# Will this change to a Trainium2 kernel pass its check?

The kernel runs 3 model parts in a row (whispd, granmoe, helium) on the 8 cores of one Trainium2 chip. It is written with Tile and Bass and kept as a source tree under src/, which a build step joins into one file. The check builds it, runs it in the instruction-level simulator with the race detector on, and compares the outputs with a reference. The source before the change passes.

## The change

~~~diff
--- a/src/common/stream.py
+++ b/src/common/stream.py
@@ -1,7 +1,7 @@
 RING = 8
 class Load:
-    def __init__(self, name, dst, src, after=(), ahead=RING):
-        self.name, self.dst, self.src, self.after, self.ahead = name, dst, src, after, ahead
+    def __init__(self, name, dst, src, after=()):
+        self.name, self.dst, self.src, self.after, self.ahead, self.gap = name, dst, src, after, RING, 0
 def slot(k, i):
     return k.sem(f"stream.{i % RING}")
 def complete(k, engine, i):
@@ -14,6 +14,8 @@
             if before >= 0:
                 complete(k, k.sp, before)
         k.sp.dma_start(out=load.dst, in_=load.src).then_inc(slot(k, i), 16)
+        for _ in range(load.gap):
+            k.sp.nop()
 def need(k, engine, index, name):
     complete(k, engine, index[name])
 
--- a/src/granmoe/experts.py
+++ b/src/granmoe/experts.py
@@ -55,11 +55,11 @@
     hidden(k, 0)
     for e in range(1, EXPERTS):
         products(k, e, ORDERS[e][:4], index)
-        if e < 3:
-            fold.matrix(k, e + 1, 0, index)
-        turned(k, e - 1)
-        if e < 3:
-            fold.matrix(k, e + 1, 1, index)
+        for m in (0, 1):
+            if m == 1:
+                turned(k, e - 1)
+            if e == 1:
+                fold.matrix(k, 3, m, index)
         products(k, e, ORDERS[e][4:], index)
         hidden(k, e)
         down(k, e - 1, index)
--- a/src/helium/loads.py
+++ b/src/helium/loads.py
@@ -1,5 +1,5 @@
 from src.common.stream import Load
-READ_OUT = (("kv.pv", 6),)
+READ_OUT = (("heads.pe", 2),)
 READ_OUT2 = (("cq.pe", 1), ("heads2.pe", 2))
 def vectors(k):
     t = k.t
--- a/src/pace.py
+++ b/src/pace.py
@@ -1,17 +1,11 @@
 STEPS = (
-    ("wco.0", 5, ()),
-    ("wco.3", 3, ()),
-    ("wup.0", 8, (("kv.vals", 6),)),
-    ("wu0.4", 3, ()),
-    ("wd0.2", 8, (("cross.mix_t", 1),)),
-    ("wu1.0", 3, ()),
-    ("wd1.0", 8, (("mlp.part", 2),)),
-    ("wd1.2", 8, (("hand.act", 1), ("hand.dve", 1))),
+    ("wco.0", 5, 3),
+    ("wg0.0", 5, 8),
+    ("k_cache.0", 8, 0),
 )
 def set(loads):
-    steps, ahead = {name: (n, after) for name, n, after in STEPS}, loads[0].ahead
+    steps, (ahead, gap) = {name: (n, gap) for name, n, gap in STEPS}, (loads[0].ahead, 0)
     for load in loads:
-        ahead, after = steps.pop(load.name, (ahead, ()))
-        load.ahead, load.after = ahead, (*after, *load.after)
+        load.ahead, load.gap = ahead, gap = steps.pop(load.name, (ahead, gap))
     assert not steps, steps
 
--- a/src/schedule.py
+++ b/src/schedule.py
@@ -119,6 +119,7 @@
     handover.scatter(k)
     fold.expert(k, 1, index)
     handover.emit(k)
+    fold.expert(k, 2, index)
 def granmoe(k, index):
     cache.zeros(k)
     exchange.blank_elsewhere(k, k.t.y0_rest, k.t.y1, k.t.y2)
~~~

## Review

The diff changes READ_OUT in src/helium/loads.py from kv.pv at 6 to heads.pe at 2. Which loads carry READ_OUT as their wait, and into which tiles do those loads write?

~~~text
$ cat -n src/helium/loads.py | sed -n '1,70p'
1	from src.common.stream import Load
2	READ_OUT = (("kv.pv", 6),)
3	READ_OUT2 = (("cq.pe", 1), ("heads2.pe", 2))
4	def vectors(k):
5	    t = k.t
6	    rows = [(t.hel_gain_in[:].rearrange("p (h c) -> p h c", h=2), k.ins["helium_g_a"].rearrange("(h p c) -> p h c", h=2, c=8))]
7	    for out, name in ((t.cos_in, "cos"), (t.sin_in, "sin")):
8	        src = k.ins["helium_" + name].rearrange("o i -> i o")
9	        rows += [(out[odd:128:2, :], src) for odd in (0, 1)]
10	    return rows
11	def caches(k):
12	    out = []
13	    for name in ("k", "v"):
14	        src, dst = k.ins[f"helium_{name}_past"].rearrange("b o s e -> s (b o) e"), getattr(k.t, name + "_cache")
15	        out += [Load(f"{name}_cache.{n}", dst[:, 8 * n : 8 * n + 8, :], src[:, 8 * n : 8 * n + 8, :], READ_OUT) for n in range(3)]
16	    return out
17	def weights(k):
18	    t, out = k.t, []
19	    for name, pieces in (("q", 4), ("k", 2), ("v", 2)):
20	        src = k.ins["helium_w_" + name].rearrange("(h p c) n -> p h c n", h=2, c=8)
21	        dst = getattr(t, f"w{name}_h")[:].rearrange("p (h c) n -> p h c n", h=2)
22	        n = 16 // pieces
23	        for i in range(pieces):
24	            h, c = divmod(n * i, 8)
25	            out.append(Load(f"w{name}_h.{i}", dst[:, h, c : c + n, :], src[:, h, c : c + n, :], READ_OUT))
26	    after, src = (*READ_OUT2, ("x2", 16)), k.ins["helium_w_o"].rearrange("(j p) n -> p j n", p=128)
27	    out += [Load(f"woh.{i}", t.woh[:, 4 * i : 4 * i + 4, :], src[:, 4 * i : 4 * i + 4, :], after) for i in range(4)]
28	    return out
~~~

READ_OUT guards k_cache.0 to 2, v_cache.0 to 2 and the wq_h, wk_h and wv_h pieces (lines 15 and 25). Where are these tiles placed, and where do the semaphores kv.pv and heads.pe and the other placements named by plan files appear?

~~~text
$ grep -rnE 'kv\.pv|heads\.pe|"heads"|k_cache|v_cache|w[qkv]_h|\bwoh\b|"kv\.|kv\.vals' src
src/pace.py:4:    ("wup.0", 8, (("kv.vals", 6),)),
src/schedule.py:74:    out_proj.gather(k, "heads", t.mix_t, t.mix_all, ("self.dve", 7))
src/schedule.py:76:    out_proj.project(k, "heads", index, "wo", t.mix_all)
src/schedule.py:96:    wait(k, k.pe, ("kv.keys", 12))
src/schedule.py:154:    sent = {"meet": 16, "heads": within, "kv.in0": 16, "kv.in1": 16, "heads2": within, "slices": within, "x2_in": 16, "x2": 16, "y1_in": 16, "mix_h": 16, "y1": 8}
src/whispd/cross_attn.py:17:        wait(k, k.pe, *(((("cq.act", 2), ("kv.keys", 8), ("consts.below", 12)), (("kv.keys", 12),), ())[j]))
src/whispd/cross_attn.py:19:            exchange.landed(k, k.pe, f"kv.in{j - 1}", 2 * exchange.EACH)
src/whispd/cross_attn.py:40:    wait(k, k.pe, ("cross.exp", u - 1) if u >= 2 else ("kv.vals", 6))
src/whispd/cross_kv.py:18:    wait(k, k.pe, ("kv.mem_t", i))
src/whispd/cross_kv.py:19:    turn(k.pe, [(k.pb[7][:, c * 128 : c * 128 + 128], t.mem[:, i, c:768:6]) for c in range(6)], t.ident).then_inc(k.sem("kv.turned"), 1)
src/whispd/cross_kv.py:22:    wait(k, k.act, ("kv.turned", i + 1), ("kv.pv", max(i - 1, 0)))
src/whispd/cross_kv.py:23:    k.act.copy(out=t.mem_t[:, i % 2], in_=k.pb[7][:, 0:768].rearrange("p (c r) -> p c r", c=6)).then_inc(k.sem("kv.mem_t"), 1)
src/whispd/cross_kv.py:29:    wait(k, k.pe, ("kv.keys", max(2 * i - 2, 0)), ("kv.mem_t", i + 1))
src/whispd/cross_kv.py:32:    last.then_inc(k.sem("kv.pk"), 1)
src/whispd/cross_kv.py:37:    wait(k, k.pe, ("kv.vals", max(i - 1, 0)), ("kv.mem_t", i + 1))
src/whispd/cross_kv.py:38:    chain(k.pe, k.ps[VALUES[i]][:, 0:192], [(mem_t[:, c, :], t.wcv[:, c, :]) for c in range(6)], opens=True).then_inc(k.sem("kv.pv"), 1)
src/whispd/cross_kv.py:40:    wait(k, k.dve, ("kv.pk", i + 1), ("bias.dve", 2))
src/whispd/cross_kv.py:41:    biases.keys_out(k, k.t.keys_c[0:E, i], k.ps[KEYS[i]], 0, 128, k.sem("kv.keys"))
src/whispd/cross_kv.py:43:    wait(k, k.act, ("kv.pv", i + 1))
src/whispd/cross_kv.py:45:    k.act.copy(out=values(k.t, i)[:, :, 0:E], in_=by_head).then_inc(k.sem("kv.vals"), 1)
src/whispd/cross_kv.py:48:    wait(k, k.pool, ("kv.keys", 2 * hi), ("kv.vals", hi))
src/whispd/cross_kv.py:50:    exchange.across_halves(k, f"kv.in{n}", [
src/whispd/mlp.py:28:    exchange.left(k, k.act, *((f"kv.in{n}", 2 * exchange.EACH) for n in (0, 1)))
src/whispd/out_proj.py:10:    wait(k, k.pe, ("vec.out", 32), ("consts.pool", 4), ("bias.dve", 3), ("kv.keys", 4))
src/whispd/norms.py:31:    wait(k, k.pe, ("kv.vals", 6))
src/whispd/norms.py:32:    prenorm.residual(k, "ln_c", residual(k, "heads"), _of(k, c.GAIN_C), _of(k, c.BIAS_C), 2, k.t.h_t[:, :, 0:96])
src/granmoe/experts.py:41:        exchange.left(k, k.dve, *((name, exchange.WITHIN) for name in ("slices", "heads", "heads2")))
src/helium/output.py:17:        need(k, k.pe, index, f"woh.{i}")
src/helium/output.py:20:        last = chain(k.pe, k.ps[6][:, B * m : B * m + B], [(t.woh[:, j, 128 * m : 128 * m + 128], t.mix_hall[:, j, :]) for j in range(16)])
src/helium/plan.py:6:    ("wq_h", [128, 16, 256], BF16),
src/helium/plan.py:7:    ("wk_h", [128, 16, 128], BF16),
src/helium/plan.py:8:    ("wv_h", [128, 16, 128], BF16),
src/helium/plan.py:9:    ("k_cache", [128, 24, 128], BF16),
src/helium/plan.py:10:    ("v_cache", [128, 24, 128], BF16),
src/helium/plan.py:11:    ("woh", [128, 16, 256], BF16),
src/helium/cache.py:29:    need(k, k.pe, index, f"k_cache.{n}")
src/helium/cache.py:30:    turn(k.pe, [(bank[:, E * i : E * i + E], t.k_cache[:, GROUP * n + i, :]) for i in range(GROUP)], t.ident).then_inc(k.sem("cache.turned"), 1)
src/helium/loads.py:2:READ_OUT = (("kv.pv", 6),)
src/helium/loads.py:27:    out += [Load(f"woh.{i}", t.woh[:, 4 * i : 4 * i + 4, :], src[:, 4 * i : 4 * i + 4, :], after) for i in range(4)]
src/helium/attend.py:43:        need(k, k.pe, index, f"v_cache.{n}")
(45 lines in all)
~~~

The k, v and weight tiles stand in src/helium/plan.py lines 6 to 10; kv.pv counts the value products, heads.pe is built in out_proj from the name heads. What base does that plan use, and what is the order of the tiles?

~~~text
$ cat -n src/helium/plan.py | sed -n '1,50p'
1	from src.common.arena import lay
2	from src.common.kinds import BF16, F32
3	from src.granmoe import plan as before
4	from src.whispd import plan as whispd
5	STREAM, _ = lay("stream", 0, [
6	    ("wq_h", [128, 16, 256], BF16),
7	    ("wk_h", [128, 16, 128], BF16),
8	    ("wv_h", [128, 16, 128], BF16),
9	    ("k_cache", [128, 24, 128], BF16),
10	    ("v_cache", [128, 24, 128], BF16),
11	    ("woh", [128, 16, 256], BF16),
12	    ("keys_t", [128, 24, 130], BF16),
13	    ("q_sparse", [128, 1560], BF16),
14	    ("x2_in", [24, 1024], BF16),
15	    ("x2", [24, 1024], BF16),
16	    ("mix_ht", [128, 2, 24], BF16),
17	    ("mix_hall", [128, 16, 24], BF16),
18	    ("y_t", [128, 2, 24], BF16),
19	    ("y_own", [24, 256], BF16),
20	    ("y2", [24, 8, 256], BF16),
21	])
22	CONSTS, _ = lay("consts", before.CONSTS_END, [
23	    ("hel_gain_in", [128, 16], BF16),
24	    ("hel_gain", [128, 16], F32),
25	    ("cos_in", [128, 1], BF16),
26	    ("sin_in", [128, 1], BF16),
27	    ("turn_by", [128, 4], F32),
28	    ("turned_cos", [128, 128], BF16),
29	    ("turn_all", [128, 128], BF16),
30	])
31	LOW, LOW_END = lay("state", before.LOW_END, [
32	    ("h_h", [128, 16, 24], BF16),
33	    ("squares", [128, 192], BF16),
34	    ("hel_rstd", [128, 24], F32),
35	    ("qk_t", [128, 72], BF16),
36	    ("v_t", [128, 24], BF16),
37	    ("v_new", [24, 128], BF16),
38	    ("hel_max", [64, 1], F32),
39	    ("hel_sum", [64, 1], F32),
40	    ("weights", [64, 129], F32),
41	    ("shares", [64, 129], BF16),
42	    ("shares_t", [128, 24, 2], BF16),
43	    ("newest", [64, 24], BF16),
44	    ("newest_t", [24, 24, 2], BF16),
45	    ("ones_all", [128, 128], BF16),
46	])
47	assert LOW_END <= whispd.AT["keys_c"]
48	PLACES = STREAM + CONSTS + LOW
~~~

The grep shows t.mem, t.mem_t and t.wcv read in cross_kv lines 19 to 38. Where are the plans of the kernel placed, including those tiles, and which names lie around them?

~~~text
$ grep -rnE 'BF16\)|F32\)|plan|PLAN|base|offset|FP8' src
src/main.py:3:from src.common import plan as shared
src/main.py:6:from src.granmoe import plan as granmoe_plan
src/main.py:8:from src.helium import plan as helium_plan
src/main.py:10:from src.whispd import plan as whispd_plan
src/main.py:17:        k = Context(tc, ins, psum, shared.PLACES + whispd_plan.PLACES + granmoe_plan.PLACES + helium_plan.PLACES)
src/common/arena.py:23:        tensor = nc.alloc_sbuf_tensor_at(name, list(shape), dtype, offset=FIRST + REGIONS[region][0] + at)
src/common/arena.py:27:    wide = psum[:, :].bitcast(BF16)
src/common/arena.py:34:        nc.psum_tensor("banks", [128, 8 * 512], F32),
src/common/consts.py:26:        pool.affine_select(out=out, in_=out, compare_op=op, fill=fill, base=0, pattern=[[-sign, n]], channel_multiplier=sign).then_inc(k.sem("consts.pool"), 1)
src/common/plan.py:4:    ("ident", [128, 128], BF16),
src/common/plan.py:5:    ("seat", [97, 96], BF16),
src/common/plan.py:6:    ("ones", [1, 192], BF16),
src/common/plan.py:7:    ("quarter", [1, 96], BF16),
src/common/plan.py:8:    ("mask", [96, 288], BF16),
src/common/plan.py:9:    ("mask_t", [96, 3, 96], BF16),
src/common/plan.py:10:    ("fold24", [96, 24], BF16),
src/common/plan.py:11:    ("fold16", [128, 16], BF16),
src/common/plan.py:12:    ("fold3", [24, 3], BF16),
src/common/plan.py:13:    ("batch", [64, 24], BF16),
src/common/plan.py:14:    ("ones_col", [128, 1], BF16),
src/whispd/plan.py:1:from src.common import plan as shared
src/whispd/plan.py:5:    ("wq", [128, 6, 192], BF16),
src/whispd/plan.py:6:    ("wk", [128, 6, 192], BF16),
src/whispd/plan.py:7:    ("wv", [128, 6, 192], BF16),
src/whispd/plan.py:8:    ("mem", [128, 6, 768], BF16),
src/whispd/plan.py:9:    ("wck", [128, 6, 192], BF16),
src/whispd/plan.py:10:    ("wcv", [128, 6, 192], BF16),
src/whispd/plan.py:11:    ("wo", [128, 6, 768], BF16),
src/whispd/plan.py:12:    ("wcq", [128, 6, 192], BF16),
src/whispd/plan.py:13:    ("wco", [128, 6, 768], BF16),
src/whispd/plan.py:14:    ("wup", [128, 6, 768], BF16),
src/whispd/plan.py:15:    ("wdown", [128, 6, 768], BF16),
src/whispd/plan.py:18:    ("rows", [1, 3456], BF16),
src/whispd/plan.py:19:    ("gains_in", [128, 36], BF16),
src/whispd/plan.py:20:    ("gains", [128, 36], F32),
src/whispd/plan.py:21:    ("k_bias", [128, 2, 3], F32),
src/whispd/plan.py:22:    ("v_bias", [128, 2, 192], BF16),
src/whispd/plan.py:25:    ("x", [97, 2, 768], BF16),
src/whispd/plan.py:26:    ("xn", [96, 2, 768], BF16),
src/whispd/plan.py:27:    ("h_t", [128, 6, 192], BF16),
(134 lines in all)
~~~

The semaphore heads.pe comes from out_proj called with the name heads at src/schedule.py lines 74 to 76. At which instructions does it count, and which tiles have been read by then?

~~~text
$ cat -n src/whispd/out_proj.py | sed -n '1,60p'
1	from src.common import exchange
2	from src.common.kinds import ds
3	from src.common.matmul import chain, row
4	from src.common.order import wait
5	from src.common.stream import need
6	from src.whispd.config import B_CO, ROWS
7	HALVES = ((0, 0, 512), (1, 512, 768))
8	def seed_x(k, index):
9	    need(k, k.pe, index, "x")
10	    wait(k, k.pe, ("vec.out", 32), ("consts.pool", 4), ("bias.dve", 3), ("kv.keys", 4))
11	    x = k.t.x[:].rearrange("q p d -> q (p d)")
12	    for bank, lo, hi in HALVES:
13	        chain(k.pe, k.ps[bank][0:ROWS, 0 : hi - lo], [(k.t.seat[:], x[:, ds(k.at.pe_half + lo, hi - lo)])], opens=True)
14	def seed_bias(k):
15	    wait(k, k.pe, ("vec.mlp", 80), ("ln_c.dve", 5), ("ln_c.act", 3))
16	    for bank, lo, hi in HALVES:
17	        row(k.pe, k.ps[bank][0:ROWS, 0 : hi - lo], k.t.ones[0:1, 0:96], k.t.rows[0:1, B_CO + lo : B_CO + hi])
18	def gather(k, name, src, out, after):
19	    wait(k, k.pool, after)
20	    exchange.within_half(k, name, lambda g, member: (out[32 * g : 32 * g + 32].rearrange("p j q -> p (j q)"), src[:]))
21	def project(k, name, index, weights, mixed):
22	    w = getattr(k.t, weights)
23	    for i in range(6):
24	        need(k, k.pe, index, f"{weights}.{i}")
25	    exchange.landed(k, k.pe, name, exchange.WITHIN)
26	    for bank, lo, hi in HALVES:
27	        chain(k.pe, k.ps[bank][0:ROWS, 0 : hi - lo], [(mixed[:, j, :], w[:, j, lo:hi]) for j in range(6)]).then_inc(k.sem(name + ".pe"), 1)
28	def residual(k, name):
29	    return [(k.ps[bank][0:ROWS, 0 : hi - lo], lo, [(name + ".pe", bank + 1)]) for bank, lo, hi in HALVES]
~~~

project at out_proj lines 26 to 27 counts heads.pe once per half, so 2 follows the last read of wo. In bytes per partition, k_cache 16384 to 22528 overlaps wck and wcv (16128 to 20736) and wo (20736 to 29952). Hazards: a load over wcv or mem before value products end, lost pace waits, pacing nops, tiles used early by fold.expert 2. Does project come after the value products on PE?

~~~text
$ cat -n src/schedule.py | sed -n '36,114p'
36	    vectors.fetch(k, k.pool, "granmoe", granmoe_loads.vectors(k))
37	    vectors.fetch(k, k.pool, "helium", helium_loads.vectors(k))
38	def whispd(k, index):
39	    self_attention(k, index)
40	    cross_attention(k, index)
41	    feed_forward(k, index)
42	def self_attention(k, index):
43	    t = k.t
44	    wait(k, k.pe, ("consts.pool", 1), ("consts.dve", 2))
45	    warm.spin(k, 30, bank=3)
46	    norms.statistics(k, index)
47	    norms.normalize(k)
48	    cross_kv.turned(k, 0, index)
49	    cross_kv.lifted(k, 0)
50	    norms.first_gains(k)
51	    qkv.seed(k)
52	    biases.keys(k)
53	    norms.turn_in(k)
54	    cross_kv.product_keys(k, 0, index)
55	    cross_kv.keys_copied(k, 0)
56	    consts.below_keys(k, 3, 8)
57	    cross_kv.product_values(k, 0, index)
58	    cross_kv.values_copied(k, 0)
59	    qkv.queries(k, index)
60	    qkv.keys(k, index)
61	    cross_kv.turned(k, 1, index)
62	    cross_kv.lifted(k, 1)
63	    self_attn.scores(k)
64	    self_attn.maxima(k)
65	    consts.below_keys(k, 8, 12)
66	    qkv.values(k, index)
67	    self_attn.rows(k)
68	    biases.values(k)
69	    self_attn.shift(k)
70	    self_attn.mix(k)
71	    cross_kv.product_keys(k, 1, index)
72	    self_attn.turned(k)
73	    cross_kv.keys_copied(k, 1)
74	    out_proj.gather(k, "heads", t.mix_t, t.mix_all, ("self.dve", 7))
75	    source_tiles(k, index)
76	    out_proj.project(k, "heads", index, "wo", t.mix_all)
77	def source_tiles(k, index):
78	    for i in range(1, 6):
79	        if i < 5:
80	            cross_kv.turned(k, i + 1, index)
81	            cross_kv.lifted(k, i + 1)
82	        if i > 1:
83	            cross_kv.product_keys(k, i, index)
84	            cross_kv.keys_copied(k, i)
85	        cross_kv.product_values(k, i, index)
86	        cross_kv.values_copied(k, i)
87	        if i == 2:
88	            out_proj.seed_x(k, index)
89	        if i == 3:
90	            cross_kv.piece(k, 0)
91	            cross_q.seed(k)
92	            norms.other_gains(k)
93	    cross_kv.piece(k, 1)
94	def cross_attention(k, index):
95	    t = k.t
96	    wait(k, k.pe, ("kv.keys", 12))
97	    warm.spin(k, 24, bank=6)
98	    norms.before_cross(k)
99	    cross_q.emit(k, index)
100	    warm.spin(k, 8, bank=6)
101	    cross_attn.emit(k, lambda: out_proj.seed_bias(k))
102	    cross_attn.finish(k)
103	    out_proj.gather(k, "heads2", t.mix_t2, t.mix_all2, ("cross.mix_t", 1))
104	    mlp.seed(k)
105	    warm.spin(k, 36, bank=3)
106	    granmoe_tokens.gain(k)
107	    fold.expert(k, 0, index)
108	    consts.emit_folds(k)
109	    cache.rotation(k)
110	    out_proj.project(k, "heads2", index, "wco", t.mix_all2)
111	def feed_forward(k, index):
112	    warm.spin(k, NORM, bank=3)
113	    norms.before_mlp(k)
114	    tables.gelu(k)
~~~

The whispd tiles wck, wcv and wo share the stream region with the helium tiles. How does the changed stream code issue loads, and what holds the queue ahead of each load, seen from line 1 of the file in the diff?

~~~text
$ cat -n src/schedule.py | sed -n '114,185p'
114	    tables.gelu(k)
115	    mlp.up(k, index)
116	    mlp.quarter(k)
117	    tables.logs(k)
118	    mlp.down(k, index)
119	    handover.scatter(k)
120	    fold.expert(k, 1, index)
121	    handover.emit(k)
122	def granmoe(k, index):
123	    cache.zeros(k)
124	    exchange.blank_elsewhere(k, k.t.y0_rest, k.t.y1, k.t.y2)
125	    granmoe_tokens.turned(k)
126	    granmoe_tokens.factor(k)
127	    tables.silu(k)
128	    granmoe_tokens.eighth(k)
129	    experts.emit(k, index)
130	    combine.part(k)
131	def helium(k, index):
132	    tables.logs(k)
133	    combine.scatter_helium(k)
134	    cache.keys(k, 0, index)
135	    cache.keys(k, 1, index)
136	    combine.gather_helium(k)
137	    cache.keys(k, 2, index)
138	    warm.spin(k, 16, bank=4)
139	    helium_tokens.emit(k)
140	    combine.scattered(k)
141	    helium_qkv.project(k, index)
142	    helium_qkv.rotate(k)
143	    attend.scores(k)
144	    attend.soft(k)
145	    attend.turned(k)
146	    attend.mix(k, index)
147	    combine.output(k)
148	    output.residual(k)
149	    warm.spin(k, 12, bank=7)
150	    output.emit(k, index)
151	def settle(k):
152	    exchange.landed(k, k.pool, "meet")
153	    within = exchange.WITHIN
154	    sent = {"meet": 16, "heads": within, "kv.in0": 16, "kv.in1": 16, "heads2": within, "slices": within, "x2_in": 16, "x2": 16, "y1_in": 16, "mix_h": 16, "y1": 8}
155	    exchange.left(k, k.pool, *sent.items())
156	    exchange.left_by_some(k, "y0", 2 * within, handover.READERS)
157	    exchange.left_by_some(k, "y0_rest", 8, handover.OTHERS)
158	    exchange.at_root(k, ("y0_rest", 24), ("y1", 64))
159	    exchange.left(k, k.pool, ("y2", 8))
160	    exchange.at_root(k, ("y2", 64))
~~~

Beyond the value products, the diff moves the folds: fold.expert for 2 and fold.matrix for 3. Which lines in src/granmoe define the fold, its waits, its scratch tiles and banks, and the loads with their after waits?

~~~text
$ grep -rnE . src/granmoe/fold.py
1:from src.common.kinds import ADD, FN, MUL
2:from src.common.order import wait
3:from src.common.stream import need
4:from src.granmoe.loads import block
5:REPEAT = 6
6:def matrix(k, e, m, index):
7:    t, w = k.t, ("wg", "wu")[m]
8:    rows = getattr(t, f"{w}{e}")
9:    need(k, k.act, index, f"{w}{e}.{block(REPEAT)}")
10:    need(k, k.dve, index, f"{w}{e}.{block(0)}")
11:    for c in (0, 1):
12:        n = 4 * e + 2 * m + c
13:        gain = lambda slot: t.moe_gain[:, slot : slot + 1]
14:        wait(k, k.act, ("moe.fd", max(n - 1, 0)), ("moe.gain", 1))
15:        k.act.activation(out=t.repeat[:, n % 2, :], in_=rows[:, REPEAT + c, :], func=FN.Copy, scale=gain(REPEAT + c)).then_inc(k.sem("moe.fa"), 1)
16:        wait(k, k.dve, ("moe.fa", n + 1), ("moe.gain", 1))
17:        k.dve.scalar_tensor_tensor(out=rows[:, c, :], in0=rows[:, c, :], scalar=gain(c), in1=t.repeat[:, n % 2, :], op0=MUL, op1=ADD).then_inc(k.sem("moe.fd"), 1)
18:def expert(k, e, index):
19:    for m in (0, 1):
20:        matrix(k, e, m, index)
~~~

schedule.py lines 54 to 76 put the product_values calls on PE before the project of heads, so PE order covers kv.pv; the stream code remains unread. fold.py lines 9 to 17 need wg and wu loads on ACT and DVE. Which waits do the loads of experts 2 and 3 carry, and could fold.expert 2 at line 122 of the changed schedule.py block them?

~~~text
$ cat -n src/granmoe/loads.py | sed -n '1,70p'
1	from src.common.stream import Load
2	from src.granmoe.config import BLOCKS, EXPERTS
3	def vectors(k):
4	    gain = k.ins["granmoe_g_m"]
5	    rows = [(k.t.moe_gain_in[:, s : s + n], gain[f : f + 128 * n].rearrange("(p c) -> p c", c=n)) for s, f, n in BLOCKS]
6	    return rows + [(k.t.gates[:], k.ins["granmoe_gates"][:, :])]
7	def block(slot):
8	    return slot // 2 * 2
9	def weights(k):
10	    out = []
11	    for e in range(EXPERTS):
12	        for short, name in (("wg", "gate"), ("wu", "up")):
13	            src, dst = k.ins["granmoe_w_" + name], getattr(k.t, f"{short}{e}")
14	            for s, f, n in BLOCKS:
15	                rows = src[e, f : f + 128 * n, :].rearrange("(p c) n -> p c n", c=n)
16	                out += [Load(f"{short}{e}.{s + c}", dst[:, s + c : s + c + 2, :], rows[:, c : c + 2, :]) for c in range(0, n, 2)]
17	        rows, dst = k.ins["granmoe_w_down"][e].rearrange("(p c) n -> p c n", c=4), getattr(k.t, f"wd{e}")
18	        out += [Load(f"wd{e}.{c}", dst[:, c, :], rows[:, c, :]) for c in range(4)]
19	    return out
~~~

Granmoe loads carry no after of their own (loads.py lines 16 and 18), so the queue order decides whether fold.expert 2 blocks. Open: queue order, placement of wg2 and wu2, moe.fd counts. How do products at the changed hunk of src/granmoe/experts.py wait for moe.fd, and who else counts on ACT and DVE there?

~~~text
$ cat -n src/granmoe/experts.py | sed -n '1,75p'
1	from src.common import exchange
2	from src.common.kinds import FN, MUL
3	from src.common.matmul import chain
4	from src.common.order import wait
5	from src.common.stream import need
6	from src.common.transpose import turn
7	from src.granmoe import fold, tokens
8	from src.granmoe.config import EXPERTS
9	from src.granmoe.loads import block
10	ORDERS = (tokens.ORDER, *((2, 3, 4, 5, 0, 1),) * (EXPERTS - 1))
11	def products(k, e, slots, index):
12	    t, ring, order = k.t, e % 2, ORDERS[e]
13	    seen = {(w, block(slot)) for w in ("wg", "wu") for slot in order[: order.index(slots[0])]}
14	    for slot in slots:
15	        if e == 0:
16	            wait(k, k.pe, ("mlp.act", 2), ("mlp.part", 2))
17	            tokens.ready(k, k.pe, slot)
18	        if slot == 0:
19	            wait(k, k.pe, ("moe.fd", 4 * e + 4))
20	        for w, bank, done, used in (("wg", 4, "moe.g", "moe.silu"), ("wu", 6, "moe.u", "moe.hid")):
21	            if slot == order[0] and e >= 2:
22	                wait(k, k.pe, (used, e - 1))
23	            if (w, block(slot)) not in seen:
24	                need(k, k.pe, index, f"{w}{e}.{block(slot)}")
25	                seen.add((w, block(slot)))
26	            last = k.pe.matmul(k.ps[bank + ring][:, :], lhsT=t.h_m[:, slot, :], rhs=getattr(t, f"{w}{e}")[:, slot, :], start=slot == order[0], stop=slot == order[-1], skip_group_check=True)
27	            if slot == order[-1]:
28	                last.then_inc(k.sem(done), 1)
29	def hidden(k, e):
30	    t, ring = k.t, e % 2
31	    wait(k, k.act, ("moe.g", e + 1), ("moe.hid", max(e - 1, 0)), ("moe.rs", 2))
32	    k.act.activation(out=t.silu[:, ring, :], in_=k.ps[4 + ring][:, :], func=FN.Silu, scale=t.moe_rstd[:, 0:1]).then_inc(k.sem("moe.silu"), 1)
33	    wait(k, k.dve, ("moe.u", e + 1), ("moe.silu", e + 1), ("moe.t", max(e - 1, 0)), ("moe.gated", 1))
34	    k.dve.scalar_tensor_tensor(out=t.hidden[:, ring, :], in0=k.ps[6 + ring][:, :], scalar=t.gated[:, e : e + 1], in1=t.silu[:, ring, :], op0=MUL, op1=MUL).then_inc(k.sem("moe.hid"), 1)
35	def turned(k, e):
36	    t, ring = k.t, e % 2
37	    wait(k, k.pe, ("moe.hid", e + 1), ("moe.hid_t", max(e - 1, 0)))
38	    turn(k.pe, [(k.pb[2 + ring][:, 128 * c : 128 * c + 128], t.hidden[:, ring, c:512:4]) for c in range(4)], t.ident).then_inc(k.sem("moe.t"), 1)
39	    wait(k, k.dve, ("moe.t", e + 1))
40	    if e == 0:
41	        exchange.left(k, k.dve, *((name, exchange.WITHIN) for name in ("slices", "heads", "heads2")))
42	    k.dve.tensor_copy(out=t.hidden_t[:, ring], in_=k.pb[2 + ring][:, 0:512].rearrange("f (c t) -> f c t", c=4)).then_inc(k.sem("moe.hid_t"), 1)
43	def down(k, e, index):
44	    t = k.t
45	    wait(k, k.pe, ("moe.hid_t", e + 1))
46	    for n in (0, 1):
47	        for c in range(4):
48	            if n == 0:
49	                need(k, k.pe, index, f"wd{e}.{c}")
50	            last = chain(k.pe, k.ps[n][:, :], [(t.hidden_t[:, e % 2, c, :], getattr(t, f"wd{e}")[:, c, 512 * n : 512 * n + 512])], opens=e == 0 and c == 0)
51	        if e == EXPERTS - 1:
52	            last.then_inc(k.sem("moe.y"), 1)
53	def emit(k, index):
54	    products(k, 0, ORDERS[0], index)
55	    hidden(k, 0)
56	    for e in range(1, EXPERTS):
57	        products(k, e, ORDERS[e][:4], index)
58	        if e < 3:
59	            fold.matrix(k, e + 1, 0, index)
60	        turned(k, e - 1)
61	        if e < 3:
62	            fold.matrix(k, e + 1, 1, index)
63	        products(k, e, ORDERS[e][4:], index)
64	        hidden(k, e)
65	        down(k, e - 1, index)
66	    turned(k, EXPERTS - 1)
67	    down(k, EXPERTS - 1, index)
~~~

experts.py line 19 awaits moe.fd at 4e+4, and the diff keeps the order fold 2 then fold 3, so the counts match. Open are placement and queue order: at which offsets lie the granmoe weights, the lay regions, the load order and the stream waits?

~~~text
$ grep -rnE 'lay\(|REGIONS =|^ *"(const|stream|state|low|weights|experts|gran)[a-z]*": |[("]w[gud]\{?[0-9e]|"repeat"|"hidden"|loads\.(weights|caches)|stream\.(emit|start|Load)|before = |load\.after|pace\.set|\("(kv|mlp|cross|mix|mem|act|up)[a-z_]*", \[|^ *for .*load' src
src/pace.py:5:    ("wu0.4", 3, ()),
src/pace.py:6:    ("wd0.2", 8, (("cross.mix_t", 1),)),
src/pace.py:7:    ("wu1.0", 3, ()),
src/pace.py:8:    ("wd1.0", 8, (("mlp.part", 2),)),
src/pace.py:9:    ("wd1.2", 8, (("hand.act", 1), ("hand.dve", 1))),
src/pace.py:13:    for load in loads:
src/pace.py:15:        load.ahead, load.after = ahead, (*after, *load.after)
src/schedule.py:14:    every = loads.weights(k) + granmoe_loads.weights(k) + helium_loads.caches(k) + helium_loads.weights(k)
src/schedule.py:15:    pace.set(every)
src/common/arena.py:6:REGIONS = {}
src/common/arena.py:12:def lay(region, start, rows):
src/common/stream.py:10:    for i, load in list(enumerate(loads))[first:end]:
src/common/stream.py:11:        for name, count in load.after:
src/common/stream.py:13:        for before in sorted({i - load.ahead, i - RING}):
src/common/plan.py:3:PLACES, END = lay("consts", 0, [
src/whispd/plan.py:4:STREAM, _ = lay("stream", 0, [
src/whispd/plan.py:8:    ("mem", [128, 6, 768], BF16),
src/whispd/plan.py:17:CONSTS, CONSTS_END = lay("consts", shared.END, [
src/whispd/plan.py:24:STATE, STATE_END = lay("state", 0, [
src/whispd/plan.py:39:    ("mixed", [96, 192], BF16),
src/whispd/plan.py:40:    ("mix_t", [32, 576], BF16),
src/whispd/plan.py:41:    ("mix_all", [128, 6, 96], BF16),
src/whispd/plan.py:45:    ("mem_t", [128, 2, 6, 128], BF16),
src/whispd/plan.py:52:OVER_X, _ = lay("state", AT["x"], [("probs_c", [128, 3, 12, 96], BF16)])
src/whispd/plan.py:53:OVER_PROBS, _ = lay("state", AT["x"], [("quarter_x", [96, 768], F32)])
src/whispd/plan.py:54:OVER_KEYS, _ = lay("state", AT["keys_c"], [
src/whispd/plan.py:58:OWN, OVER_END = lay("state", AT["keys_c"] + 7680, [("own", [24, 768], BF16)])
src/whispd/plan.py:61:OVER_MEM, _ = lay("state", AT["mem_t"] + 1536, [("y0_rest", [64, 768], BF16)])
src/granmoe/experts.py:49:                need(k, k.pe, index, f"wd{e}.{c}")
src/granmoe/experts.py:50:            last = chain(k.pe, k.ps[n][:, :], [(t.hidden_t[:, e % 2, c, :], getattr(t, f"wd{e}")[:, c, 512 * n : 512 * n + 512])], opens=e == 0 and c == 0)
src/granmoe/plan.py:4:EXPERTS, _ = lay("experts", 0, [(f"{n}{e}", [128, 4, 1024] if n == "wd" else [128, 8, 512], BF16) for e in range(4) for n in ("wg", "wu", "wd")])
src/granmoe/plan.py:5:CONSTS, CONSTS_END = lay("consts", before.CONSTS_END, [
src/granmoe/plan.py:14:LOW, LOW_END = lay("state", 0, [
src/granmoe/plan.py:18:    ("hidden", [128, 2, 512], BF16),
src/granmoe/plan.py:22:HIGH, HIGH_END = lay("state", before.AT["keys_c"], [
src/granmoe/plan.py:28:FAR, FAR_END = lay("state", before.AT["values_c"], [
src/granmoe/plan.py:34:FOLD, _ = lay("state", before.STATE_END, [("repeat", [128, 2, 512], BF16)])
src/granmoe/loads.py:17:        rows, dst = k.ins["granmoe_w_down"][e].rearrange("(p c) n -> p c n", c=4), getattr(k.t, f"wd{e}")
src/granmoe/loads.py:18:        out += [Load(f"wd{e}.{c}", dst[:, c, :], rows[:, c, :]) for c in range(4)]
src/helium/plan.py:5:STREAM, _ = lay("stream", 0, [
(44 lines in all)
~~~

granmoe/plan.py line 4 puts the expert weights in the region experts, line 34 puts repeat at STATE_END, and schedule.py line 14 orders whispd, granmoe, caches, helium. Still open are the SP queue, the dropped ahead argument and nop. Who passes ahead to Load, who uses nop or the SP engine, and where are the loads issued?

~~~text
$ grep -rnE 'ahead|nop\(|k\.sp\b|[^.]Load\(|stream\.(load|run|feed|issue|emit|start|put|go|push)|every|stream import|"(moe\.hid|moe\.fa|moe\.fd|hand\.act|hand\.dve)"' src
src/pace.py:9:    ("wd1.2", 8, (("hand.act", 1), ("hand.dve", 1))),
src/pace.py:12:    steps, ahead = {name: (n, after) for name, n, after in STEPS}, loads[0].ahead
src/pace.py:14:        ahead, after = steps.pop(load.name, (ahead, ()))
src/pace.py:15:        load.ahead, load.after = ahead, (*after, *load.after)
src/schedule.py:14:    every = loads.weights(k) + granmoe_loads.weights(k) + helium_loads.caches(k) + helium_loads.weights(k)
src/schedule.py:15:    pace.set(every)
src/schedule.py:16:    index = {load.name: i for i, load in enumerate(every)}
src/schedule.py:17:    enter(k, every)
src/schedule.py:22:def enter(k, every):
src/schedule.py:23:    stream.issue(k, every, 0, 1)
src/schedule.py:24:    vectors.fetch(k, k.sp, "gain", loads.group(k, "gain"))
src/schedule.py:25:    stream.issue(k, every, 1)
src/common/stream.py:3:    def __init__(self, name, dst, src, after=(), ahead=RING):
src/common/stream.py:4:        self.name, self.dst, self.src, self.after, self.ahead = name, dst, src, after, ahead
src/common/stream.py:12:            k.sp.wait_ge(k.sem(name), count)
src/common/stream.py:13:        for before in sorted({i - load.ahead, i - RING}):
src/common/stream.py:15:                complete(k, k.sp, before)
src/common/stream.py:16:        k.sp.dma_start(out=load.dst, in_=load.src).then_inc(slot(k, i), 16)
src/whispd/cross_q.py:5:from src.common.stream import need
src/whispd/cross_kv.py:4:from src.common.stream import need
src/whispd/handover.py:30:    k.act.copy(out=t.own[:, 0:512], in_=k.ps[2][0:OWN, :]).then_inc(k.sem("hand.act"), 1)
src/whispd/handover.py:32:    k.dve.tensor_copy(out=t.own[:, 512:768], in_=k.ps[3][0:OWN, 0:256]).then_inc(k.sem("hand.dve"), 1)
src/whispd/handover.py:33:    wait(k, k.pool, ("hand.act", 1), ("hand.dve", 1))
src/whispd/mlp.py:6:from src.common.stream import need
src/whispd/out_proj.py:5:from src.common.stream import need
src/whispd/loads.py:1:from src.common.stream import Load
src/whispd/loads.py:24:    return [Load(f"{dst}.{i}", w[:, n * i : n * i + n, :], src[:, n * i : n * i + n, :]) for i in range(pieces)]
src/whispd/loads.py:27:    mem = [Load(f"mem.{a}", k.t.mem[:, a:b, :], mem[:, a:b, :]) for a, b in ((0, 1), (1, 3), (3, 6))]
src/whispd/loads.py:29:    down = [Load(f"wdown.{m}", k.t.wdown[:, m, :], down[:, m, :]) for m in range(6)]
src/whispd/loads.py:31:        Load("x", k.t.x[0:96], k.ins["whispd_x"].rearrange("(p r) d -> r p d", p=2)),
src/whispd/qkv.py:5:from src.common.stream import need
src/whispd/norms.py:3:from src.common.stream import need
src/granmoe/tokens.py:16:    wait(k, k.pe, ("hand.act", 1), ("hand.dve", 1))
src/granmoe/experts.py:5:from src.common.stream import need
src/granmoe/experts.py:19:            wait(k, k.pe, ("moe.fd", 4 * e + 4))
src/granmoe/experts.py:20:        for w, bank, done, used in (("wg", 4, "moe.g", "moe.silu"), ("wu", 6, "moe.u", "moe.hid")):
src/granmoe/experts.py:31:    wait(k, k.act, ("moe.g", e + 1), ("moe.hid", max(e - 1, 0)), ("moe.rs", 2))
src/granmoe/experts.py:34:    k.dve.scalar_tensor_tensor(out=t.hidden[:, ring, :], in0=k.ps[6 + ring][:, :], scalar=t.gated[:, e : e + 1], in1=t.silu[:, ring, :], op0=MUL, op1=MUL).then_inc(k.sem("moe.hid"), 1)
src/granmoe/experts.py:37:    wait(k, k.pe, ("moe.hid", e + 1), ("moe.hid_t", max(e - 1, 0)))
src/granmoe/fold.py:3:from src.common.stream import need
(55 lines in all)
~~~

The last grep showed SP issuing the loads through stream.issue at schedule.py lines 23 and 25, and the Load calls on shown lines pass no ahead; 15 of 55 lines were cut. It showed no nop in the old source, so that method remains unread. The verdict asks whether the new ordering holds in the check.

## Verdict

1. The change swaps READ_OUT from kv.pv 6 to heads.pe 2, drops the waits in pace.py, adds SP nops and moves the fold of expert 2 before the experts.
2. Memory: helium q, k, v weights and both caches occupy stream bytes 0 to 28672. Whispd wq to wcv end at 20736 and wo spans 20736 to 29952. out_proj.py line 27 counts heads.pe after each reading of wo; schedule.py lines 57 to 76 put the value products before it on PE. The count 2 therefore covers mem, wcv and wo, more than kv.pv 6 did. The other QKV readers likely run on PE too; their bodies were not read.
3. Lost pace waits: granmoe weights lie in the region experts, and whispd loads carry no after on the lines shown, so those waits likely served pacing.
4. Ring: stream.py line 13 still waits for i - RING, so a slot semaphore has one load in flight.
5. Fold: the order of n stays 8 to 11, then 12 to 15, matching moe.fd 4e + 4. repeat lies at STATE_END. Loads of wg2 and wu2 stand before the caches (schedule.py line 14) and have no after, so ACT and DVE do not block a load they need.
6. Open: the nop method and the cut grep lines. The heaviest risk, the overwrite of wo, comes out closed.

Forecast: passes.

## The check

~~~text
tile_stack_whispd_granmoe_helium.py: 47 modules, 1650 lines
Relative error of output 0 in the simulator: 4.685e-03
Relative error of output 1 in the simulator: 5.063e-03
Relative error of output 2 in the simulator: 6.052e-03
1 passed
~~~

## What the pass rests on

The changed kernel passed, with relative errors of 4.685e-03, 5.063e-03 and 6.052e-03, so its nops and loads were accepted. The wait that most carries the change is likely READ_OUT, heads.pe at 2. Does the documentation say whether the race detector judges by recorded order or by simulated time?

~~~text
$ grep -rnE '[Rr]ace ?([Dd]etect|[Cc]ondition)|happens.before|vector clock' docs
(library or docs, not printed)
~~~

The changed stream code was described by the diff, and the wait of SP on load.after was seen at stream.py lines 11 and 12 by grep. Does any other wait in the file stand between the whispd loads and the first helium cache load?

~~~text
$ cat -n src/common/stream.py | sed -n '1,24p'
1	RING = 8
2	class Load:
3	    def __init__(self, name, dst, src, after=()):
4	        self.name, self.dst, self.src, self.after, self.ahead, self.gap = name, dst, src, after, RING, 0
5	def slot(k, i):
6	    return k.sem(f"stream.{i % RING}")
7	def complete(k, engine, i):
8	    engine.wait_ge(slot(k, i), 16 * (i // RING + 1))
9	def issue(k, loads, first=0, end=None):
10	    for i, load in list(enumerate(loads))[first:end]:
11	        for name, count in load.after:
12	            k.sp.wait_ge(k.sem(name), count)
13	        for before in sorted({i - load.ahead, i - RING}):
14	            if before >= 0:
15	                complete(k, k.sp, before)
16	        k.sp.dma_start(out=load.dst, in_=load.src).then_inc(slot(k, i), 16)
17	        for _ in range(load.gap):
18	            k.sp.nop()
19	def need(k, engine, index, name):
20	    complete(k, engine, index[name])
~~~

The documentation lines speak of unwaited pairs and unordered accesses, which likely means the detector judges by order and not by time. stream.py lines 13 to 15 await earlier loads and no PE semaphore. Is the second count of heads.pe what keeps the cache load off wo?

READ_OUT at heads.pe 2 holds the SP queue before k_cache.0 until both halves of project have read wo. k_cache spans stream bytes 16384 to 22528 and wo starts at 20736. k_cache.2 (8 slices of 256 bytes) starts at 20480, so it covers columns 512 to 767 of wo row 0, at 21760 to 22272, which the second chain reads. With the count 1 only the first chain is awaited. The ring waits at stream.py line 15 concern DMA completions alone, so the load and this read of wo should race.

~~~diff
--- a/src/helium/loads.py
+++ b/src/helium/loads.py
@@ -1,5 +1,5 @@
 from src.common.stream import Load
-READ_OUT = (("heads.pe", 2),)
+READ_OUT = (("heads.pe", 1),)
 READ_OUT2 = (("cq.pe", 1), ("heads2.pe", 2))
 def vectors(k):
     t = k.t
~~~

The build succeeds and the race detector raises RaceCondition between a DMA write into k_cache or v_cache and a PE matmul that reads wo in the second chain of project.

~~~text
tile_stack_whispd_granmoe_helium.py: 47 modules, 1650 lines
E   concourse.bass_interp.WorkerRaceCondition: Worker process crashed during simulation: 1 (exit code 1), 2 (exit code 1), 3 (exit code 1), 4 (exit code 1), 5 (exit code 1), 6 (exit code 1), 7 (exit code 1), 8 (exit code 1)
E   Worker 1 raised bass_rust.RaceCondition: Single-core race (core 0)
E   WRITE(timed_kernel/k_cache_186) without proper synchronization with prior op READ(timed_kernel/wo_111) which is PE instruction #271, but this WRITE is only synchronized with PE instructions through #270. The current op is SDMA packets on HWDGE queue of SP (qSPDynamicHW) engines 0,1,2,3,4,5,6,7,8,9,10,11,12,13,14,15 (#86 on engine 0).
E   Prior Instruction I-7128 :  PE Matmult out=[dt.float32@banks_set+512:[[4096, 96], [1, 256]]] in=[dt.bfloat16@timed_kernel/wo_111_set+512:[[4608, 128], [1, 256]], dt.bfloat16@timed_kernel/mix_all_137_set:[[576, 128], [1, 96]]] start_tensor_calc=False stop_tensor_calc=False tile_size=(128, 128) tile_position=(0, 0)  layer=timed_kernel
E   Current Instruction I-891 :  SP DMACopy wait:S[stream.4]>=160 out=[dt.bfloat16@timed_kernel/k_cache_186_set+2048:[[3072, 128], [128, 8], [1, 128]]] in=[dt.bfloat16@helium_k_past_set+262144:[[128, 128], [16384, 8], [1, 128]]] queue=qSPDynamicHW mode=Copy oob_is_err=True cce_op=AluOpType.bypass single_packet=False ant_dge_precooked=True  update:S[stream.4]+=16 layer=timed_kernel
E   Prior READ AP: PhysicalAccessPattern(ap=[[4608, 128], [1, 256]], offset=512, dtype=dt.bfloat16, dynamic_ap_info=None, memref='timed_kernel/wo_111', memsetref='timed_kernel/wo_111_set', shape_register=None, bass_ap=None)
E   Current WRITE AP: PhysicalAccessPattern(ap=[[3072, 128], [128, 8], [1, 128]], offset=2048, dtype=dt.bfloat16, dynamic_ap_info=None, memref='timed_kernel/k_cache_186', memsetref='timed_kernel/k_cache_186_set', shape_register=None, bass_ap=None)
E   Shadow view of prior READ:521
E   Shadow view of current WRITE:555
E   Prior Instruction Traceback:
E     File "test_sim_stack_whispd_granmoe_helium.py", line 1161, in test_tile_stack_whispd_granmoe_helium
E       _rtest()
E     File "test_sim_stack_whispd_granmoe_helium.py", line 867, in test_tile_stack_whispd_granmoe_helium
E       _ret = tile_stack_whispd_granmoe_helium_kernel(tc, ins, outs)
E     File "src/main.py:19, in tile_stack_whispd_granmoe_helium_kernel
E       schedule__emit(k)
E     File "src/schedule.py:18, in schedule__emit
E       schedule__whispd(k, index)
E     File "src/schedule.py:39, in schedule__whispd
E       schedule__self_attention(k, index)
E     File "src/schedule.py:76, in schedule__self_attention
E       whispd_out_proj__project(k, "heads", index, "wo", t.mix_all)
E     File "src/whispd/out_proj.py:27, in whispd_out_proj__project
E       common_matmul__chain(k.pe, k.ps[bank][0:whispd_config__ROWS, 0 : hi - lo], [(mixed[:, j, :], w[:, j, lo:hi]) for j in range(6)]).then_inc(k.sem(name + ".pe"), 1)
E     File "src/common/matmul.py:4, in common_matmul__chain
E       last = pe.matmul(out, lhsT=lhs_t, rhs=rhs, start=opens and i == 0, stop=i == len(pairs) - 1, skip_group_check=True)
E   Current Instruction Traceback:
E     File "test_sim_stack_whispd_granmoe_helium.py", line 1161, in test_tile_stack_whispd_granmoe_helium
E       _rtest()
E     File "test_sim_stack_whispd_granmoe_helium.py", line 867, in test_tile_stack_whispd_granmoe_helium
E       _ret = tile_stack_whispd_granmoe_helium_kernel(tc, ins, outs)
E     File "src/main.py:19, in tile_stack_whispd_granmoe_helium_kernel
E       schedule__emit(k)
E     File "src/schedule.py:17, in schedule__emit
E       schedule__enter(k, every)
E     File "src/schedule.py:25, in schedule__enter
E       common_stream__issue(k, every, 1)
E     File "src/common/stream.py:16, in common_stream__issue
E       k.sp.dma_start(out=load.dst, in_=load.src).then_inc(common_stream__slot(k, i), 16)
E   caused by RuntimeError: in instruction I-891: OpDebugInfo(OpDebugInfoData { op_name: None, tensorizer_id: None, filename: Some("tile_stack_whispd_granmoe_helium.py"), lineno: Some(210), bass_funcname: Some("common_stream__issue"), kernel_name: Some("test_tile_stack_whispd_granmoe_helium:timed_kernel"), 
E   (The other workers' errors are in this exception's `raised`, and on stderr.)
1 failed
~~~

## Why

The change passes with READ_OUT in src/helium/loads.py at heads.pe 2. SP waits for that count before it issues the cache loads, and project in src/whispd/out_proj.py reaches it after its second chain has read wo. With the count at 1, the detector raised RaceCondition: the write to k_cache at element 2048 was synchronized with PE instructions through #270 only, while #271 read wo. The runs do not isolate the moved folds, the nops or each removed pace wait. The old kv.pv 6 preceded project on PE, so removed waits in src/pace.py, such as mlp.part 2 ahead of wd1.0, likely ordered these loads behind the reads of wo. In these runs the load over wo held when SP's waits ahead of it covered the last read of wo, and failed when they stopped one chain short.

Read before the verdict: src/helium/loads.py:1-70, src/helium/plan.py:1-50, src/whispd/out_proj.py:1-60, src/schedule.py:36-114, src/schedule.py:114-185, src/granmoe/loads.py:1-70, src/granmoe/experts.py:1-75.
